# Will this change to a Trainium2 kernel pass its check?

The kernel runs 4 model parts in a row (lintf, samvit, mingru, tinystar) on the 8 cores of one Trainium2 chip. It is written with Tile and Bass and kept as a source tree under src/, which a build step joins into one file. The check builds it, runs it in the instruction-level simulator with the race detector on, and compares the outputs with a reference. The source before the change passes.

## The change

~~~diff
--- a/src/mingru/gates.py
+++ b/src/mingru/gates.py
@@ -13,8 +13,8 @@
     th, feed, side, keep, shut, trail, zs = (k.t["min_" + n] for n in ("th", "feed", "side", "keep", "shut", "trail", "zs"))
     (f, mf), (u, mu), (y, my) = project(k, s)
     m = s.act.activation(th[:], f, ACT.Tanh, bias=k.t["min_halfb"][:], scale=0.5, after=[mf], last=[k.banks[plan.F]])
-    ms = s.pool.tensor_scalar(shut[:], th[:], -0.5, 0.5, OP.mult, OP.add, after=[m])
-    mk = s.dve.tensor_scalar(keep[:], th[:], 0.5, 0.5, OP.mult, OP.add, after=[m])
+    ms = s.dve.tensor_scalar(shut[:], th[:], -0.5, 0.5, OP.mult, OP.add, after=[m])
+    mk = s.dve.tensor_scalar(keep[:], th[:], 0.5, 0.5, OP.mult, OP.add)
     my = s.act.activation(side[:], y, ACT.Silu, after=[my], last=[k.banks[plan.Y]])
     mu = s.dve.scalar_tensor_tensor(feed[:], u, vectors.column(k, "mingru_b_u"), shut[:], OP.add, OP.mult, after=[mu, ms], last=[k.banks[plan.U]])
     m = s.dve.tensor_tensor_scan(trail[:], keep[:], feed[:], 0.0, OP.mult, OP.add, after=[mk, mu])
--- a/src/schedule.py
+++ b/src/schedule.py
@@ -39,9 +39,10 @@
         groups[16:16] = [tin_loads.past(ins, "k"), tin_loads.past(ins, "v")]
         take = Stream(k, groups, ORDER).take
         pid = setup.first(k, take)
-        take(3)
+        take(1)
         sam_bias.load(k, k.sp, pid)
         vectors.load(k, "samvit", k.sp)
+        take(1)
         setup.zeros(k)
         lintf(k, take)
         samvit(k, take)
@@ -51,7 +52,7 @@
     with section(k, "lin_in") as s:
         state.run(k, s, norm_in.run(k, s, norm_in.stats(k, s)))
     exchange.all_gather(k, "state", k.t["lin_parts"][:], k.t["lin_part"][:].rearrange(FLAT), "R p c -> S p R c")
-    take(6, "sent lin_part")
+    take(7, "sent lin_part")
     vectors.load(k, "mingru", k.sp)
     vectors.load(k, "tinystar", k.sp)
     with section(k, "lin_q") as s:
@@ -115,6 +116,8 @@
     exchange.all_gather(k, "normed", k.t["min_h"][:], k.t["min_sh"][:].rearrange(FLAT), "R p c -> S p R c")
     exchange.all_gather(k, "x", k.t["min_x"][:], k.t["sam_y"][:, 0:4, :].rearrange(FLAT), "R p c -> S p R c")
     take(1, "min_h")
+    with section(k, "tin_pair_keys") as s:
+        tin_keys.pair_keys(k, s)
     with section(k, "sam_rows") as s:
         rows.to_rows(k, s, k.t["sam_y"], k.t["sam_rows"][:], sam_plan.ROWS)
         s.holds(k.t["sam_y"], k.t["sam_rows"], k.t["ident"])
@@ -125,7 +128,7 @@
         gates.run(k, s)
     tables.use(k, "ln_exp")
     exchange.all_to_all(k, "z", k.t["min_z"][:], k.t["min_zs"][:].rearrange(FLAT), "R p (S c) -> S p R c")
-    take(6, "sent min_zs")
+    take(4, "sent min_zs")
     with section(k, "min_own") as s:
         own.run(k, s)
     outputs.send(k, "y1")
@@ -133,11 +136,12 @@
     outputs.store(k, "y0")
     with section(k, "tin_turn") as s:
         tin_keys.turn(k, s, range(6))
+    take(2)
     outputs.store(k, "y1")
+    with section(k, "tin_pair_values") as s:
+        tin_keys.pair_values(k, s)
     with section(k, "min_attend") as s:
         min_second.attend(k, s)
-    with section(k, "tin_values") as s:
-        tin_keys.pair_values(k, s)
     with section(k, "min_mlp") as s:
         min_second.mlp(k, s)
     tables.use(k, "ln_exp")
--- a/src/tinystar/keys.py
+++ b/src/tinystar/keys.py
@@ -14,28 +14,33 @@
     for name in ("q", "kn", "vn"):
         s.pool.memset(k.t["tin_" + name][:], 0.0)
     s.holds(m, *(k.t["tin_" + n] for n in ("q", "kn", "vn")))
+def pair_up(k, s, name, slot):
+    main = k.w[name].rearrange("p (c a) (j e) -> p c a j e", a=2, e=64)
+    dst = slot[:, 0:3840].rearrange("p (c j a e) -> p c j a e", c=PAIRS, j=MAIN, a=2)
+    for a in range(2):
+        s.pool.tensor_copy(dst[:, :, :, a, :], main[:, :, a])
+    k.w[name + "2"], k.w[name + "2_tail"] = dst, slot[:, 3840:4608].rearrange("p (c e) -> p c e", c=PAIRS)
+    s.holds(slot, k.slot_of[name])
+    return k.w[name + "2_tail"]
+def pair_keys(k, s):
+    tail = pair_up(k, s, "tin_k", k.slot_of["lin_wo"])
+    for a in (0, 64):
+        s.pool.tensor_copy(tail[:, :, a : a + 64], k.w["tin_k_tail"])
 def turn(k, s, pairs):
-    main, tail, kt, tt = k.w["tin_k"].rearrange("p b (j e) -> p b j e", e=64), k.w["tin_k_tail"], k.t["tin_kt"], k.t["tin_tt"]
+    main, tail, kt, tt = k.w["tin_k2"], k.w["tin_k2_tail"], k.t["tin_kt"], k.t["tin_tt"]
     free = {}
     for c in pairs:
         b = plan.TURN[c % 2]
         ps = bank(k, b, [P, 6, P], BF)
-        tiles = [(ps[a * 64 : a * 64 + 64, j, :], main[:, 2 * c + a, j, :]) for a in range(2) for j in range(MAIN)]
-        tiles += [(ps[a * 64 : a * 64 + 64, MAIN, :], tail[:, c, :]) for a in range(2)]
+        tiles = [(ps[:, j, :], main[:, c, j].rearrange("p a e -> p (a e)")) for j in range(MAIN)] + [(ps[:, MAIN, :], tail[:, c, :])]
         m = mm.transposes(s.pe, tiles, k.t["ident"][:], after=free.get(b, ()))
         copy = (s.dve.tensor_copy, s.act.copy)[c % 2]
         copy(kt[:, c], ps[:, 0:MAIN], after=[m])
         free[b] = [copy(tt[:, c], ps[:, MAIN])]
-    s.holds(kt, tt, k.t["ident"], k.slot_of["tin_k"], *(k.banks[b] for b in plan.TURN))
+    s.holds(kt, tt, k.t["ident"], k.slot_of["lin_wo"], *(k.banks[b] for b in plan.TURN))
 def pair_values(k, s):
-    main, tail, slot = k.w["tin_v"].rearrange("p (c a) (j e) -> p c a j e", a=2, e=64), k.w["tin_v_tail"], k.slot_of["tin_k"]
-    v2 = slot[:, 0:3840].rearrange("p (c j a e) -> p c j a e", c=PAIRS, j=MAIN, a=2)
-    v2_tail = slot[:, 3840:4608].rearrange("p (c e) -> p c e", c=PAIRS)
-    z = s.pool.memset(v2_tail, 0.0)
-    for a in range(2):
-        s.dve.tensor_copy(v2[:, :, :, a, :], main[:, :, a])
+    tail = pair_up(k, s, "tin_v", k.slot_of["tin_k"])
+    s.pool.memset(tail, 0.0)
     for a in (0, 64):
-        s.act.copy(v2_tail[a : a + 64, :, a : a + 64], tail[a : a + 64], after=[z])
-    k.w["tin_v2"], k.w["tin_v2_tail"] = v2, v2_tail
-    s.holds(slot, k.slot_of["tin_v"])
+        s.pool.tensor_copy(tail[a : a + 64, :, a : a + 64], k.w["tin_v_tail"][a : a + 64])
 
~~~

## Review

The diff moves take calls, reuses the slot of lin_wo for paired keys and shifts copies to the Pool engine. This read of src/schedule.py, the file of the moved take calls, asks in what order the load groups stand and where the first takes fall.

~~~text
$ cat -n src/schedule.py | sed -n '1,75p'
1	from contextlib import ExitStack
2	from src import outputs, setup
3	from src.common import arena, consts, exchange, mm, rows, tables, vectors
4	from src.common.kit import Kit
5	from src.common.section import section
6	from src.common.stream import Stream
7	from src.lintf import loads as lin_loads
8	from src.lintf import mix, norm_in, query, state
9	from src.lintf import plan as lin_plan
10	from src.lintf import second as lin_second
11	from src.mingru import gates, own, stats
12	from src.mingru import loads as min_loads
13	from src.mingru import plan as min_plan
14	from src.mingru import second as min_second
15	from src.samvit import attention as sam_attention
16	from src.samvit import bias as sam_bias
17	from src.samvit import loads as sam_loads
18	from src.samvit import plan as sam_plan
19	from src.samvit import project_in
20	from src.samvit import second as sam_second
21	from src.tinystar import attention as tin_attention
22	from src.tinystar import keys as tin_keys
23	from src.tinystar import loads as tin_loads
24	from src.tinystar import plan as tin_plan
25	from src.tinystar import queries
26	from src.tinystar import second as tin_second
27	SLOTS = 16
28	FLAT = "p a b -> p (a b)"
29	ORDER = [*range(16), 0, 6, 7, 8, 9, 10, 11, 12, 13, 1, 2]
30	PLANS = (consts.PLAN, vectors.PLAN, lin_plan.TENSORS, sam_plan.TENSORS, min_plan.TENSORS, tin_plan.TENSORS)
31	def run(tc, ins, outs):
32	    with ExitStack() as es:
33	        k = Kit(tc, ins, outs)
34	        es.enter_context(arena.placed(k, PLANS, SLOTS))
35	        k.gathers = outputs.gathers(k)
36	        es.enter_context(exchange.opened(k, k.gathers))
37	        es.enter_context(tc.manual_schedule())
38	        groups = [*lin_loads.loads(ins), *sam_loads.loads(ins), *min_loads.loads(ins), *tin_loads.loads(ins)]
39	        groups[16:16] = [tin_loads.past(ins, "k"), tin_loads.past(ins, "v")]
40	        take = Stream(k, groups, ORDER).take
41	        pid = setup.first(k, take)
42	        take(3)
43	        sam_bias.load(k, k.sp, pid)
44	        vectors.load(k, "samvit", k.sp)
45	        setup.zeros(k)
46	        lintf(k, take)
47	        samvit(k, take)
48	        mingru(k, take)
49	        tinystar(k, take)
50	def lintf(k, take):
51	    with section(k, "lin_in") as s:
52	        state.run(k, s, norm_in.run(k, s, norm_in.stats(k, s)))
53	    exchange.all_gather(k, "state", k.t["lin_parts"][:], k.t["lin_part"][:].rearrange(FLAT), "R p c -> S p R c")
54	    take(6, "sent lin_part")
55	    vectors.load(k, "mingru", k.sp)
56	    vectors.load(k, "tinystar", k.sp)
57	    with section(k, "lin_q") as s:
58	        query.run(k, s)
59	    with section(k, "cols_lintf") as s:
60	        vectors.columns(k, s, "lintf", 2)
61	    with section(k, "lin_attend1") as s:
62	        x2 = lin_second.output(k, s, 1, mix.mixed(k, s, 1, mix.state(k, s)))
63	        ready = lin_second.normed(k, s, 1, *x2)
64	        tables.use(k, "gelu")
65	        lin_second.down(k, s, 1, x2[0], lin_second.up(k, s, 1, ready))
66	    tables.use(k, "ln_exp")
67	    with section(k, "cols_samvit") as s:
68	        vectors.columns(k, s, "samvit", 3)
69	def lintf_first_half(k, part):
70	    if part == 0:
71	        with section(k, "lin_mixed0") as s:
72	            mix.mixed(k, s, 0)
73	    if part == 1:
74	        with section(k, "lin_norm0") as s:
75	            lin_second.normed(k, s, 0, *lin_second.output(k, s, 0, None))
~~~

Lines 27, 29 and 38-40 give 16 slots, 27 entries in ORDER, and two past groups inserted at index 16; the first takes stand at lines 41, 42 and 54. This read of src/schedule.py from line 76 on, where the later hunks fall, asks which takes and sections surround tin_pair_keys, tin_turn and tin_pair_values.

~~~text
$ cat -n src/schedule.py | sed -n '76,155p'
76	    if part == 2:
77	        with section(k, "lin_up0") as s:
78	            lin_second.up(k, s, 0)
79	    if part == 3:
80	        with section(k, "lin_down0") as s:
81	            rows.to_rows(k, s, k.t["lin_y0"], k.t["lin_rows0"][:], lin_plan.REST[0]["rows"], [lin_second.down(k, s, 0)])
82	            s.holds(k.t["lin_rows0"])
83	def samvit(k, take):
84	    with section(k, "sam_kv") as s:
85	        project_in.keys_values(k, s)
86	    exchange.pair_swap(k, "kv", [(k.t["sam_k"][:, 1], k.t["sam_k"][:, 0]), (k.t["sam_v"][64:128, :], k.t["sam_v"][0:64, :])])
87	    take(4)
88	    with section(k, "sam_q") as s:
89	        project_in.queries(k, s)
90	        rows.to_rows(k, s, k.t["lin_y1"], k.t["lin_rows1"][:], lin_plan.REST[1]["rows"])
91	        s.holds(k.t["lin_rows1"], k.t["lin_y1"])
92	    outputs.send(k, "y0", 1)
93	    lintf_first_half(k, 0)
94	    with section(k, "sam_attention") as s:
95	        sam_second.attend(k, s, sam_attention.run(k, s))
96	    exchange.pair_swap(k, "hidden_in", [(k.t["sam_hh"][:, 1], k.t["sam_hh"][:, 0])])
97	    take(6)
98	    lintf_first_half(k, 1)
99	    with section(k, "idle") as s:
100	        mm.idle(k, s, 7, sam_plan.UP[0])
101	    tables.use(k, "gelu")
102	    with section(k, "sam_mlp") as s:
103	        sam_second.mlp(k, s)
104	    exchange.pair_swap(k, "sums", [(k.t["sam_recv"][:], k.t["sam_send"][:])])
105	    lintf_first_half(k, 2)
106	    tables.use(k, "ln_exp")
107	    with section(k, "min_cols") as s:
108	        vectors.columns(k, s, "mingru", 0)
109	    with section(k, "min_gain") as s:
110	        stats.fold_gain(k, s)
111	def mingru(k, take):
112	    with section(k, "sam_finish") as s:
113	        stats.normed(k, s, sam_second.finish(k, s, 4))
114	    tables.use(k, "silu")
115	    exchange.all_gather(k, "normed", k.t["min_h"][:], k.t["min_sh"][:].rearrange(FLAT), "R p c -> S p R c")
116	    exchange.all_gather(k, "x", k.t["min_x"][:], k.t["sam_y"][:, 0:4, :].rearrange(FLAT), "R p c -> S p R c")
117	    take(1, "min_h")
118	    with section(k, "sam_rows") as s:
119	        rows.to_rows(k, s, k.t["sam_y"], k.t["sam_rows"][:], sam_plan.ROWS)
120	        s.holds(k.t["sam_y"], k.t["sam_rows"], k.t["ident"])
121	    with section(k, "tin_cols") as s:
122	        vectors.columns(k, s, "tinystar", 1)
123	    lintf_first_half(k, 3)
124	    with section(k, "min_gates") as s:
125	        gates.run(k, s)
126	    tables.use(k, "ln_exp")
127	    exchange.all_to_all(k, "z", k.t["min_z"][:], k.t["min_zs"][:].rearrange(FLAT), "R p (S c) -> S p R c")
128	    take(6, "sent min_zs")
129	    with section(k, "min_own") as s:
130	        own.run(k, s)
131	    outputs.send(k, "y1")
132	    outputs.send(k, "y0", 0)
133	    outputs.store(k, "y0")
134	    with section(k, "tin_turn") as s:
135	        tin_keys.turn(k, s, range(6))
136	    outputs.store(k, "y1")
137	    with section(k, "min_attend") as s:
138	        min_second.attend(k, s)
139	    with section(k, "tin_values") as s:
140	        tin_keys.pair_values(k, s)
141	    with section(k, "min_mlp") as s:
142	        min_second.mlp(k, s)
143	    tables.use(k, "ln_exp")
144	def tinystar(k, take):
145	    with section(k, "tin_attention") as s:
146	        ready = queries.normed(k, s)
147	        q = queries.spread_heads(k, s, ready)
148	        mk, mv = queries.new_key_value(k, s)
149	        p = tin_attention.probabilities(k, s, tin_attention.maxima(k, s, q, mk))
150	        tin_second.attend(k, s, tin_attention.values(k, s, p, mv))
151	    tables.use(k, "gelu")
152	    exchange.all_gather(k, "step", k.t["tin_hh"][:], k.t["tin_hn"][:].rearrange(FLAT), "R p c -> S p R c")
153	    with section(k, "min_rows") as s:
154	        rows.to_rows(k, s, k.t["min_y"], k.t["min_rows"][:], min_plan.ROWS)
155	        s.holds(k.t["min_y"], k.t["min_rows"], k.t["ident"])
~~~

The Stream imported at line 6 of src/schedule.py and constructed at line 40 decides what each take does. This read of src/common/stream.py asks how a load names its slot, what it waits for, and when k.slot_of and k.w are set.

~~~text
$ cat -n src/common/stream.py | sed -n '1,60p'
1	from math import prod
2	from src.common.arena import SLOT
3	from src.common.kit import P
4	RUN = 512
5	SEMS = 8
6	PATTERNS = {1: ("p (a) -> p a",), 2: ("p (a b) -> p a b",), 3: ("p (a b c) -> p a b c",)}
7	def whole(src, *shape):
8	    return [(lambda v: v, src)], shape
9	def strips(src, *shape):
10	    n = shape[-1]
11	    return [(lambda v, c=c: v[:, :, c : min(c + RUN, n)], src[:, :, c : min(c + RUN, n)]) for c in range(0, n, RUN)], shape
12	def cols(w, lo=0, hi=None):
13	    hi = w.shape[1] if hi is None else hi
14	    return strips(w[:, lo:hi].rearrange("(k p) n -> p k n", p=P), w.shape[0] // P, hi - lo)
15	def rows(w, lo, hi):
16	    return strips(w[lo * P : hi * P, :].rearrange("(k p) n -> p k n", p=P), hi - lo, w.shape[1])
17	def side_by_side(*ws):
18	    kk, n = ws[0].shape
19	    pieces = [(lambda v, i=i: v[:, :, i, :], w[:, :].rearrange("(k p) n -> p k n", p=P)) for i, w in enumerate(ws)]
20	    return pieces, (kk // P, len(ws), n)
21	class Stream:
22	    def __init__(self, k, groups, order):
23	        self.k, self.groups, self.order, self.next = k, list(groups), order, 0
24	        self.sems = [k.tc.alloc_semaphore(f"load{i}") for i in range(SEMS)]
25	    def load(self, queue, behind=()):
26	        k, i, group, sem = self.k, self.order[self.next], self.groups[self.next], self.sems[self.next % SEMS]
27	        slot, at, n, done = k.slots[i], 0, 0, {}
28	        with k.tc.tile_critical(name=f"load{self.next}", done=done):
29	            for name in behind:
30	                nop = queue.clobber_nop if name.startswith("sent ") else queue.keepalive_nop
31	                nop([queue.lower_ap(k.t[name.removeprefix("sent ")][:])])
32	            for name, (pieces, shape) in group:
33	                size = prod(shape)
34	                view = slot[:, at : at + size].rearrange(*PATTERNS[len(shape)], **dict(zip("abc", shape)))
35	                for select, src in pieces:
36	                    queue.dma_start(out=select(view), in_=src).then_inc(sem, 16)
37	                    n += 16
38	                k.w[name], k.slot_of[name] = view, slot
39	                at += size
40	            assert at <= SLOT, group
41	            done[(sem, n)] = [slot[:], *(k.t[name.removeprefix("sent ")][:] for name in behind)]
42	        self.next += 1
43	    def take(self, n, *behind, queue=None):
44	        for i in range(n):
45	            self.load(queue or self.k.sp, () if i else behind)
~~~

src/common/stream.py lines 26-38 place group number next in slot ORDER[next] on semaphore next modulo 8. The hazards are: a group used before its load, a slot overwritten early, a reused load semaphore, and a queue blocked. This read of src/lintf/loads.py, imported at schedule.py line 7, asks which groups hold lin_wo and the tensors of the moved load.

~~~text
$ cat -n src/lintf/loads.py | sed -n '1,50p'
1	from src.common.stream import cols, rows
2	def loads(ins):
3	    yield [("lin_wk", cols(ins["lintf_w_k"])), ("lin_wv", cols(ins["lintf_w_v"]))]
4	    yield [("lin_wq", cols(ins["lintf_w_q"])), ("lin_wo", cols(ins["lintf_w_o"]))]
5	    for i in range(2):
6	        yield [(f"lin_up{i}", cols(ins["lintf_w_mup"], i * 1024, i * 1024 + 1024))]
7	    for i in range(2):
8	        yield [(f"lin_down{i}", rows(ins["lintf_w_mdown"], i * 8, i * 8 + 8))]
~~~

Line 39 of src/schedule.py inserts tin_loads.past for k and v at indexes 16 and 17. This read of src/tinystar/loads.py asks what shape tin_k, tin_k_tail, tin_v and tin_v_tail have.

~~~text
$ cat -n src/tinystar/loads.py | sed -n '1,40p'
1	from src.common.stream import cols, rows, side_by_side, whole
2	def cache(past):
3	    main = whole(past[:, 0, 0:640, :].rearrange("b (p j) e -> p b (j e)", j=5), 12, 320)
4	    tail = past[:, 0, 640:704, :].rearrange("(c a) p e -> a p c e", a=2)
5	    return main, ([(lambda v, a=a: v[a * 64 : a * 64 + 64], tail[a]) for a in range(2)], (6, 64))
6	def past(ins, c):
7	    main, tail = cache(ins[f"tinystar_{c}_past"])
8	    return [(f"tin_{c}", main), (f"tin_{c}_tail", tail)]
9	def loads(ins):
10	    yield [("tin_wq", cols(ins["tinystar_w_q"]))]
11	    yield [("tin_wkk", side_by_side(ins["tinystar_w_k"], ins["tinystar_w_k"])), ("tin_wv", cols(ins["tinystar_w_v"]))]
12	    yield [("tin_wo", cols(ins["tinystar_w_o"]))]
13	    yield [("tin_up0", cols(ins["tinystar_w_up"])), ("tin_down0", rows(ins["tinystar_w_down"], 0, 3))]
~~~

The diff changes the reader of tin_k, the writer of tin_v2 and the use of the slot of lin_wo; the loads place tin_k, tin_v and lin_wo. This grep over src asks for lines that name those weights, k.slot_of or SLOT.

~~~text
$ grep -rnE 'slot_of|lin_w|tin_k\b|tin_v2|tin_v\b|tin_k_tail|SLOT\b|"tin_k|tin_kt|tin_tt|def run\(k, s|def first|take\(' src
src/tinystar/queries.py:24:    s.holds(h, qs, q, k.t["swap"], k.t["ident"], k.t["vec_tinystar"], k.slot_of["tin_wq"], k.banks[plan.SWAP])
src/tinystar/queries.py:34:    s.holds(kn, vn, k.slot_of["tin_wkk"])
src/tinystar/plan.py:3:    ("keys", "tin_kt", [P, 6, 5, P], BF),
src/tinystar/plan.py:4:    ("keys", "tin_tt", [P, 6, P], BF),
src/tinystar/plan.py:7:    ("keys", "tin_kn", [P, P], BF),
src/tinystar/attention.py:49:    main, tail = k.w["tin_v2"], k.w["tin_v2_tail"]
src/tinystar/attention.py:68:    s.holds(vn, rinv, mix, tmp, p, k.t["ones"], k.t["swap"], k.slot_of["tin_k"], *(k.banks[b] for b in (plan.MIX, plan.ACROSS)))
src/tinystar/keys.py:18:    main, tail, kt, tt = k.w["tin_k"].rearrange("p b (j e) -> p b j e", e=64), k.w["tin_k_tail"], k.t["tin_kt"], k.t["tin_tt"]
src/tinystar/keys.py:29:    s.holds(kt, tt, k.t["ident"], k.slot_of["tin_k"], *(k.banks[b] for b in plan.TURN))
src/tinystar/keys.py:31:    main, tail, slot = k.w["tin_v"].rearrange("p (c a) (j e) -> p c a j e", a=2, e=64), k.w["tin_v_tail"], k.slot_of["tin_k"]
src/tinystar/keys.py:39:    k.w["tin_v2"], k.w["tin_v2_tail"] = v2, v2_tail
src/tinystar/keys.py:40:    s.holds(slot, k.slot_of["tin_v"])
src/tinystar/second.py:13:    s.holds(y, mix, x2, x2b, hn, *(k.t["tin_" + n] for n in ("sq", "c", "t", "rstd")), k.slot_of["tin_wo"])
src/tinystar/second.py:24:    s.holds(k.t["tin_hh"], hid, part, k.t["ident"], k.t["vec_tinystar"], k.slot_of["tin_up0"])
src/samvit/project_in.py:20:    s.holds(*(k.t[n] for n in ("ident", "ones", EPS, "vec_samvit", "cols_samvit")), k.slot_of["sam_wk"], k.slot_of["sam_wv"])
src/samvit/project_in.py:27:    s.holds(h, q, k.t["ident"], k.t["vec_samvit"], k.slot_of["sam_wq"], k.banks[plan.Q])
src/samvit/attention.py:25:def run(k, s):
src/samvit/second.py:13:    s.holds(y, mix, x2, x2b, hh, *(k.t["sam_" + n] for n in ("sq", "c", "t", "rstd")), k.slot_of["sam_wo"])
src/samvit/second.py:27:    s.holds(hh, hid, x2, own, k.t["ident"], k.t["vec_samvit"], *(k.slot_of[n] for n in ("sam_up0", "sam_up1", "sam_down0", "sam_down1")))
src/schedule.py:42:        take(3)
src/schedule.py:54:    take(6, "sent lin_part")
src/schedule.py:87:    take(4)
src/schedule.py:97:    take(6)
src/schedule.py:117:    take(1, "min_h")
src/schedule.py:128:    take(6, "sent min_zs")
src/common/kit.py:13:        self.t, self.banks, self.w, self.slot_of = {}, [], {}, {}
src/common/arena.py:5:SLOT = 4608
src/common/arena.py:25:    base, total = {}, slots * SLOT * 2
src/common/arena.py:38:        k.slots = [nc.alloc_sbuf_tensor_at(f"slot{i}", [P, SLOT], BF, offset=base + i * SLOT * 2) for i in range(slots)]
src/common/stream.py:2:from src.common.arena import SLOT
src/common/stream.py:38:                k.w[name], k.slot_of[name] = view, slot
src/common/stream.py:40:            assert at <= SLOT, group
src/common/stream.py:43:    def take(self, n, *behind, queue=None):
src/setup.py:6:def first(k, take):
src/setup.py:13:    take(1, queue=k.act)
src/mingru/gates.py:11:    s.holds(h, k.slot_of["min_w3"])
src/mingru/gates.py:12:def run(k, s):
src/mingru/stats.py:11:    s.holds(k.slot_of["min_w3"], k.t["min_halfb"], k.t["cols_mingru"])
src/mingru/own.py:3:def run(k, s):
src/mingru/second.py:14:    s.holds(z, own, x2, x2b, *(k.t["min_" + n] for n in ("sq", "t", "rstd", "hm")), k.slot_of["min_wo"])
(55 lines in all)
~~~

src/tinystar/loads.py yields four groups, so with the two past groups the last two entries of ORDER, slots 1 and 2, likely take tin_wo and tin_up0; lintf group 1 holds lin_wo, slot 1. The read of src/common/section.py asks what s.holds orders between sections.

~~~text
$ cat -n src/common/section.py | sed -n '1,80p'
1	from contextlib import contextmanager
2	NAMES = ("pe", "act", "dve", "pool")
3	class Lane:
4	    def __init__(self, name, engine, sem, done):
5	        self.engine, self.sem, self.done, self.n, self.passed = engine, sem, done, 0, {}
6	        self.serial = name == "pool"
7	    def wait(self, *marks):
8	        for lane, n in filter(None, marks):
9	            if self.passed.get(id(lane), 0) < n:
10	                self.engine.wait_ge(lane.sem, n)
11	                self.passed[id(lane)] = n
12	    def count(self, inst, last=()):
13	        inst.then_inc(self.sem, 1)
14	        self.n += 1
15	        if last:
16	            self.done.setdefault((self.sem, self.n), []).extend(t[:] for t in last)
17	        return self, self.n
18	    def __getattr__(self, name):
19	        call = getattr(self.engine, name)
20	        def counted(*args, after=(), last=(), **kw):
21	            self.wait(*after, (self, self.n) if self.serial else None)
22	            return self.count(call(*args, **kw), last)
23	        return counted
24	class Section:
25	    def __init__(self, k):
26	        self.done, self.held = {}, []
27	        self.lanes = [Lane(n, getattr(k, n), k.sems[n], self.done) for n in NAMES]
28	        self.pe, self.act, self.dve, self.pool = self.lanes
29	    def holds(self, *tensors):
30	        self.held += [t[:] for t in tensors]
31	    def close(self):
32	        for lane in self.lanes:
33	            if lane.n:
34	                self.done.setdefault((lane.sem, lane.n), []).extend(self.held)
35	@contextmanager
36	def section(k, name):
37	    s = Section(k)
38	    with k.tc.tile_critical(name=name, done=s.done):
39	        yield s
40	        s.close()
~~~

The moved take of group 3, lin_up1, and the reuse of the slot of lin_wo depend on who reads lin_wo and the up weights. This read of src/lintf/second.py, called at schedule.py lines 62-65 and 75, asks where each is read and which slots its holds name.

~~~text
$ cat -n src/lintf/second.py | sed -n '1,50p'
1	from src.common import gelu, mm, norm, project
2	from src.common.kit import OP, P
3	from src.lintf import plan
4	from src.lintf.config import EPS, HT, KT, N, WIDTH
5	def output(k, s, half, mixed):
6	    b = plan.REST[half]
7	    x, mix, x2, x2b = k.t["lin_x"], k.t["lin_mix"], k.t["lin_x2"], k.t["lin_x2b"]
8	    residual = lambda m: (x[:, m * P : (m + 1) * P], k.t["ident"][:, half * N : half * N + N])
9	    w = mm.column_blocks([k.w["lin_wo"]], KT)
10	    out, m = project.project(k, s, b["out"], w, lambda kt: mix[:, kt, :], KT, KT, N, "lintf_b_o", residual, ready=lambda kt: [mixed])
11	    mm.idle(k, s, half, b["norm"][0])
12	    xb, xf = project.split_sum(k, s, "lin", out, b["out"], [m])
13	    s.holds(x, mix, x2, x2b, k.t["ident"], k.t["vec_lintf"], k.slot_of["lin_wo"])
14	    return xf, xb
15	def normed(k, s, half, xf, xb):
16	    b, x2, x2b = plan.REST[half], k.t["lin_x2"], k.t["lin_x2b"]
17	    ready = norm.feature_norm(k, s, "lin", x2[:], x2b[:], k.t["lin_hn"], range(KT), WIDTH, EPS, "lintf_g_m", "lintf_b_m", b["norm"], (xf, xb), idle=(3 * half, 4 * half, b["up"][0]))
18	    s.holds(x2, x2b, *(k.t["lin_" + n] for n in ("sq", "c", "t", "rstd", "hn")), k.t["ones"], k.t[EPS], k.t["cols_lintf"])
19	    return ready
20	def up(k, s, half, ready=(None,) * KT):
21	    h, hid = k.t["lin_hn"], k.t["lin_hid"]
22	    w = mm.column_blocks([k.w["lin_up0"], k.w["lin_up1"]], 8)
23	    marks = gelu.up(k, s, lambda kt: h[:, kt, :], ready, w, KT, HT, N, "lintf_b_mup", plan.REST[half]["up"], hid)
24	    s.holds(h, hid, k.t["ident"], k.t["vec_lintf"], k.slot_of["lin_up0"], k.slot_of["lin_up1"])
25	    return marks
26	def down(k, s, half, xf=None, ready=(None,) * HT):
27	    b, hid, y = plan.REST[half]["down"], k.t["lin_hid"], k.t[f"lin_y{half}"]
28	    w = mm.row_blocks([k.w["lin_down0"], k.w["lin_down1"]], 8)
29	    (out,), (m,) = gelu.down(k, s, hid, ready, w, HT, KT, N, "lintf_b_mdown", [b])
30	    m = s.dve.tensor_tensor(y[:], out, k.t["lin_x2"][:], OP.add, after=[m, xf], last=[k.banks[b]])
31	    s.holds(hid, y, k.t["lin_x2"], k.t["ident"], k.t["vec_lintf"], k.slot_of["lin_down0"], k.slot_of["lin_down1"])
32	    return m
~~~

src/common/stream.py line 41 hands tile_critical a semaphore and a count in done, and semaphores repeat every eight loads. This grep in lib/concourse asks where tile_critical and its done argument are implemented.

~~~text
$ grep -rnE 'def tile_critical|done\b.*(sem|dict|None)|def clobber_nop|def keepalive_nop|manual_schedule' lib/concourse
(library or docs, not printed)
~~~

The grep pointed to lib/concourse/tile_rust.pyi lines 849 and 854 for tile_critical and its done map; clearing is not yet shown. src/common/section.py lines 6-21 show that Pool waits for its own last instruction. This read asks what a done entry orders and how a reused semaphore is reset.

~~~text
$ cat -n lib/concourse/tile_rust.pyi | sed -n '849,925p'
(library or docs, not printed)
~~~

Loads 25 and 26 move behind tin_turn. This grep over src asks for yields of a group, queue choices and the lines of setup.py that touch sp or pool queues.

~~~text
$ grep -rnE 'yield \[|k\.sp|k\.pool|k\.act|queue|zeros|tin_kk|tin_wo|tin_up0|min_up|min_down' src
src/tinystar/loads.py:10:    yield [("tin_wq", cols(ins["tinystar_w_q"]))]
src/tinystar/loads.py:11:    yield [("tin_wkk", side_by_side(ins["tinystar_w_k"], ins["tinystar_w_k"])), ("tin_wv", cols(ins["tinystar_w_v"]))]
src/tinystar/loads.py:12:    yield [("tin_wo", cols(ins["tinystar_w_o"]))]
src/tinystar/loads.py:13:    yield [("tin_up0", cols(ins["tinystar_w_up"])), ("tin_down0", rows(ins["tinystar_w_down"], 0, 3))]
src/tinystar/second.py:9:    w = mm.column_blocks([k.w["tin_wo"]], KT)
src/tinystar/second.py:13:    s.holds(y, mix, x2, x2b, hn, *(k.t["tin_" + n] for n in ("sq", "c", "t", "rstd")), k.slot_of["tin_wo"])
src/tinystar/second.py:17:    up, down = mm.column_blocks([k.w["tin_up0"]], HT), mm.row_blocks([k.w["tin_down0"]], HT)
src/tinystar/second.py:24:    s.holds(k.t["tin_hh"], hid, part, k.t["ident"], k.t["vec_tinystar"], k.slot_of["tin_up0"])
src/samvit/bias.py:3:def load(k, queue, pid):
src/samvit/bias.py:9:            queue.dma_start(out=pb[a * 64 : a * 64 + 64, :, other, :], in_=AP(tensor=table, offset=at, ap=[[1, 64], [2046, 6], [1, 64]]))
src/samvit/loads.py:4:        yield [("sam_w" + w, cols(ins["samvit_w_" + w]))]
src/samvit/loads.py:5:    yield [("sam_wo", cols(ins["samvit_w_o"]))]
src/samvit/loads.py:7:        yield [(f"sam_up{i}", cols(ins["samvit_w_up"], i * 768, i * 768 + 768))]
src/samvit/loads.py:9:        yield [(f"sam_down{i}", rows(ins["samvit_w_down"], i * 6, i * 6 + 6))]
src/schedule.py:43:        sam_bias.load(k, k.sp, pid)
src/schedule.py:44:        vectors.load(k, "samvit", k.sp)
src/schedule.py:45:        setup.zeros(k)
src/schedule.py:55:    vectors.load(k, "mingru", k.sp)
src/schedule.py:56:    vectors.load(k, "tinystar", k.sp)
src/common/rank0.py:24:                k.pool.dma_start(out=out[rows, :], in_=src)
src/common/rank0.py:33:                k.sp.dma_start(out=out[at(1) : at(8), :], in_=gather[at(1) : at(8), :])
src/common/rank0.py:42:            k.sp.dma_start(out=out[:, :], in_=rows[0 : CORES * n, :])
src/common/stream.py:25:    def load(self, queue, behind=()):
src/common/stream.py:30:                nop = queue.clobber_nop if name.startswith("sent ") else queue.keepalive_nop
src/common/stream.py:31:                nop([queue.lower_ap(k.t[name.removeprefix("sent ")][:])])
src/common/stream.py:36:                    queue.dma_start(out=select(view), in_=src).then_inc(sem, 16)
src/common/stream.py:43:    def take(self, n, *behind, queue=None):
src/common/stream.py:45:            self.load(queue or self.k.sp, () if i else behind)
src/common/tables.py:3:    k.act.preload_act_table_set(SETS[name])
src/common/vectors.py:15:def load(k, layer, queue):
src/common/vectors.py:26:                queue.dma_start(out=dst, in_=src).then_inc(sem, 16)
src/setup.py:9:    vectors.load(k, "first", k.act)
src/setup.py:10:    pid, x = k.sp.partition_id(), k.t["lin_x"]
src/setup.py:12:        k.sp.dma_start(out=x[half * 64 : half * 64 + 64, :], in_=k.ins["lintf_x"][ds(pid * 64 + half * 512, 64), :])
src/setup.py:13:    take(1, queue=k.act)
src/setup.py:15:    vectors.load(k, "lintf", k.act)
src/setup.py:22:def zeros(k):
src/setup.py:23:    k.pool.memset(k.t["sam_q"][:], 0.0)
src/setup.py:28:    k.pid = k.pool.partition_id()
src/mingru/loads.py:3:    yield [("min_w3", side_by_side(*(ins["mingru_w_" + c] for c in "yuf")))]
(49 lines in all)
~~~

The stub lines did not show resets. The yields give lintf 0-5 and samvit 6-13; the mingru list was cut to its first group. This grep in docs asks what orders a done entry and a semaphore reused by later critical blocks.

~~~text
$ grep -rnE 'tile_critical|done=|`done`|done map|done entry|reset|semaphore.*(clear|reuse|again)' docs
(library or docs, not printed)
~~~

The docs grep pointed to 02-tile.md lines 118-175: counts in done are relative to section entry, so sections may share a semaphore; it did not show how a wait is kept from a later load's increments. Still unread are src/mingru/loads.py past its first group, plan.py placements and the exchange code. The question for the run is whether the changed kernel passes.

## Verdict

1. The change moves takes, pairs keys into lin_wo's slot, and runs the pairing on Pool. 2. Slot 1 weighs most. take(1) in setup.py:13, then 1+1+7+4+6+1+4, gives 25 loads, numbers 0-24; ORDER has 16+11 = 27 entries, and the new takes sum to 1+1+1+7+4+6+1+4+2 = 27. Thus 0-24 precede tin_turn and 25-26 (slots 1 and 2) follow its reads. lin_wo is held at lintf/second.py:13, and half 0 finishes with it at schedule.py:98, before pair_keys. 3. Load 3, lin_up1, is taken at line 54 and read at second.py:22, after line 54. 4. Loads 25-26 are likely tin_wo and tin_up0, read in second.py:9 and 17 of tinystar, later; the mingru group count was not read. 5. Pairing: section.py:21 makes Pool wait for its last instruction, so the tail memset precedes the copies. pair_up holds both slots; 3840+768 = 4608 = SLOT. The transposed pairs give the old rows. 6. gates: keep follows shut on DVE, which waited for the tanh. 7. Queue: SP waits for turn; the lines read show no wait of turn on SP work behind it. 8. Open: load 25 shares semaphore 1 with load 17, whose reader pair_values is traced later both before and after the change; how Tile guards this was not read. Exchange code is also open. Both are weighed as likely harmless.

Forecast: passes.

## The check

~~~text
tile_stack_lintf_samvit_mingru_tinystar.py: 48 modules, 1437 lines
Relative error of output 0 in the simulator: 2.576e-03
Relative error of output 1 in the simulator: 3.557e-03
Relative error of output 2 in the simulator: 4.698e-03
Relative error of output 3 in the simulator: 5.226e-03
1 passed
~~~

## What the pass rests on

The run passed, so the order of load 25, turn and slot 1 is compatible with the reference, though the pass does not show that it decides. Takes 4 and 2 replace the single take of 6. This run asks what the check reports when loads 25 and 26 are traced ahead of tin_turn again, with the keys still paired in lin_wo's slot.

The split of the take after min_zs keeps load 25, which ORDER places in slot 1, behind tin_turn. pair_keys now writes the paired keys into slot 1, the slot of lin_wo, and turn reads them there. With take(6) ahead of turn, Tile should order load 25 after pair_keys and turn after load 25, so nothing races or waits in a circle. Turn should then transpose likely tin_wo weights instead of keys, through the same slot tensor. The kernel should end with wrong values in the tinystar output.

~~~diff
--- a/src/schedule.py
+++ b/src/schedule.py
@@ -128,7 +128,7 @@
         gates.run(k, s)
     tables.use(k, "ln_exp")
     exchange.all_to_all(k, "z", k.t["min_z"][:], k.t["min_zs"][:].rearrange(FLAT), "R p (S c) -> S p R c")
-    take(4, "sent min_zs")
+    take(6, "sent min_zs")
     with section(k, "min_own") as s:
         own.run(k, s)
     outputs.send(k, "y1")
@@ -136,7 +136,6 @@
     outputs.store(k, "y0")
     with section(k, "tin_turn") as s:
         tin_keys.turn(k, s, range(6))
-    take(2)
     outputs.store(k, "y1")
     with section(k, "tin_pair_values") as s:
         tin_keys.pair_values(k, s)
~~~

Wrong values: the build and the race detector should accept the order, the run should end, and the comparison should fail for the tinystar output, likely output 3, while the other outputs should keep their small errors.

~~~text
tile_stack_lintf_samvit_mingru_tinystar.py: 48 modules, 1436 lines
Relative error of output 0 in the simulator: 2.576e-03
Relative error of output 1 in the simulator: 3.557e-03
Relative error of output 2 in the simulator: 4.698e-03
Relative error of output 3 in the simulator: 1.054e-01
E   AssertionError: relative error 1.054258e-01 > 2e-2 in output 3
E   assert 0.10542576980055253 < 0.02
1 failed
~~~

## Why

In src/tinystar/keys.py, pair_keys writes the paired keys into the slot of lin_wo, slot 1, and turn reads them there. ORDER in src/schedule.py sends load 25 to slot 1 as well. The change traces take(4) before tin_turn and take(2) after it, so load 25 comes behind turn's reads. With take(6) restored ahead of tin_turn and take(2) removed, output 3 failed at 1.054e-01 against 5.226e-03, while outputs 0 to 2 kept their errors and no race was reported. That run moved loads 25 and 26 together, so it does not isolate load 25, nor does it test the Pool copies or the gates edit. Across these versions, output 3 held where no load into the slot of turn's keys was traced between their arrival there and turn, and failed where one was.

Read before the verdict: src/schedule.py:1-75, src/schedule.py:76-155, src/common/stream.py:1-60, src/lintf/loads.py:1-50, src/tinystar/loads.py:1-40, src/common/section.py:1-80, src/lintf/second.py:1-50, lib/concourse/tile_rust.pyi:849-925.
